# Will this change to a Trainium2 kernel pass its check?

The kernel runs 3 model parts in a row (starcoder3, gmlpb, pe) on the 8 cores of one Trainium2 chip. It is written with Tile and Bass and kept as a source tree under src/, which a build step joins into one file. The check builds it, runs it in the instruction-level simulator with the race detector on, and compares the outputs with a reference. The source before the change passes.

## The change

~~~diff
--- a/src/common/exchange.py
+++ b/src/common/exchange.py
@@ -1,10 +1,11 @@
 from contextlib import contextmanager
-from concourse import mybir
+from concourse import bass, mybir
 from concourse.libnrt import PhysicalAddress, get_dma_mask_from_physical, logical_to_physical_core_id
 from src.common.kern import CORES, EVERYONE
 class Meeting:
-    def __init__(self, k, cc):
-        self.k, self.cc, self.turn = k, cc, 0
+    def __init__(self, k, cc, refills):
+        self.k, self.cc, self.turn, self.sources = k, cc, 0, []
+        self.local = None if refills else cc.sems[-1]
     def to_root(self, out, pieces):
         sem = self.cc.sems[self.turn]
         self.turn += 1
@@ -13,29 +14,36 @@
             places = [logical_to_physical_core_id(arm.logical - rank + r, arm.node_id_4) for r in range(CORES)]
             root = PhysicalAddress.from_phys(places[0], node_id=arm.node_id_4)
             masks = [get_dma_mask_from_physical(place, places[0]) for place in places]
-            target = dict(remote_sem=sem, pid=root.pnc, routing_id=root.rid, dma_engine_mask=masks[rank])
+            moves = []
             for piece, rows in pieces:
-                self.cc.remote_dma(piece(rank), rows, **target)
+                moves.append(([bass.Src(rows)], [bass.Dst(piece(rank), rid=root.rid, pnc=root.pnc, write_sem=sem.sem)]))
+            self.cc.remote_dma_fused([bass.RemoteDMATransfer(dma_engine_mask=masks[rank], pieces=moves)])
             if rank == 0:
-                arrivals = sum(bin(mask).count("1") for mask in masks) * len(pieces)
-                self.cc.wait_inc(sem, arrivals, acquire=[out])
-    def exchange(self, out, mine, whole=None, **pattern):
+                self.cc.wait_inc(sem, sum(bin(mask).count("1") for mask in masks), acquire=[out])
+    def exchange(self, out, mine, source=None, **pattern):
         sem = self.cc.sems[self.turn]
         self.turn += 1
-        n = self.cc.remote_dma_broadcast_einops(out, mine, remote_sem=sem, **pattern)
-        self.cc.wait_inc(sem, n, acquire=[out if whole is None else whole])
+        n = self.cc.remote_dma_broadcast_einops(out, mine, remote_sem=sem, local_sem=self.local, **pattern)
+        self.sources.append(mine if source is None else source)
+        self.cc.wait_inc(sem, n, acquire=[out])
+    def over(self):
+        if self.local:
+            n = len(self.sources) * self.k.nc.gpsimd.remote_dma_broadcast_local_sem_inc
+            self.cc.wait_inc(self.local, n, acquire_for_writing=self.sources)
     def gather(self, out, mine, pattern):
         self.exchange(out, mine, repeat=pattern)
-    def scatter(self, out, mine, pattern):
-        self.exchange(out, mine, rearrange=pattern)
+    def scatter(self, out, mine, pattern, source=None):
+        self.exchange(out, mine, source, rearrange=pattern)
     def gather_turned(self, all_, own):
         self.gather(all_.rearrange("q c b t -> q c (b t)"), own[:].rearrange("q b t -> q (b t)"), "R q f -> S q R f")
     def scatter_rows(self, received, parts):
         self.scatter(received, parts, "R (S p) f -> S (R p) f")
 @contextmanager
-def meeting(k, outs, stream=None, n=None):
-    with k.tc.collective(replica_groups=EVERYONE, shared_outs=outs, sems=n or len(outs), stream=stream) as cc:
-        one = Meeting(k, cc)
+def meeting(k, outs, stream=None, n=None, refills=True):
+    n = n or len(outs)
+    with k.tc.collective(replica_groups=EVERYONE, shared_outs=outs, sems=n + (not refills), stream=stream) as cc:
+        one = Meeting(k, cc, refills)
         yield one
-        assert one.turn == (n or len(outs)), "a semaphore of the meeting is not used"
+        assert one.turn == n, "a semaphore of the meeting is not used"
+        one.over()
 
--- a/src/common/flip.py
+++ b/src/common/flip.py
@@ -13,13 +13,16 @@
     if on_act:
         return k.ACT.mark(k.act.activation(out, in_, ACT.Identity, bias=bias, scale=gain))
     return k.DVE.mark(k.dve.tensor_scalar(out, in_, gain, bias, OP.mult, OP.add))
-def turn_rows(k, own, block, blocks, ready, gain, bias, banks, on_act=False):
+def turn_rows(k, own, block, blocks, ready, gain, bias, banks, on_act=False, tiles=None):
     rows, bank = own.shape[-1], banks.take(k.PE)
     k.PE.wait(ready)
     view, turned = flip(k, bank, [block(b) for b in blocks], k.mem["ident"][:], rows)
     (k.ACT if on_act else k.DVE).wait(turned)
     for i, b in enumerate(blocks):
-        point = affine_copy(k, on_act, own[:, i, :], view[:, i, :], gain(b), bias(b))
+        out, in_ = own[:, i, :], view[:, i, :]
+        if tiles:
+            out, in_ = out.rearrange("q (t p) -> q t p", t=tiles), in_.rearrange("q (p t) -> q t p", t=tiles)
+        point = affine_copy(k, on_act, out, in_, gain(b), bias(b))
     banks.free(point)
     return point
 
--- a/src/common/rows.py
+++ b/src/common/rows.py
@@ -1,7 +1,9 @@
 from concourse import bass
 P, OWN = 128, 16
 def own_rows(k, dram, cols):
-    return dram.rearrange("(t q) f -> t q f", q=P)[:, bass.ds(k.pid * OWN, OWN), cols]
+    return dram.rearrange("(t q) f -> q t f", q=P)[bass.ds(k.pid * OWN, OWN), :, cols]
+def own_tile(k, dram, t):
+    return dram[bass.ds(k.pid * OWN + P * t, OWN), :]
 def natural(by_core, first, n):
     cols = by_core[:, :, OWN * first : OWN * (first + n)]
     return cols.rearrange("q c (t p) -> q t c p", p=OWN)
--- a/src/pe/layer.py
+++ b/src/pe/layer.py
@@ -36,7 +36,7 @@
     k.rest.fill("pe_qkv")
     recv = [m[f"pe_recv{t}"][:] for t in range(TILES)]
     high = [k.rest.output(range(2)), k.rest.output(range(2, 5))]
-    with meeting(k, recv + [m["pe_h2"][:], high[0].all[:], *k.rest.buffers(range(3, 5))]) as meet:
+    with meeting(k, recv + [m["pe_h2"][:], high[0].all[:], *k.rest.buffers(range(3, 5))], refills=False) as meet:
         k.rest.send(meet, range(3, 5))
         attend.run(k, k.rest.pieces(3))
         send_parts(k, meet)
@@ -53,7 +53,7 @@
         meet.gather_turned(m["pe_h2"][:], m["pe_h2_own"])
         owned.base(k, 1, lambda cols: m["pe_x4"][:, cols])
         k.rest.fill("pe_h2")
-    with meeting(k, recv + [high[1].all[:]] + [half[:] for half in halves]) as meet:
+    with meeting(k, recv + [high[1].all[:]] + [half[:] for half in halves], refills=False) as meet:
         high[1].send(meet)
         with section(k, "pe_mlp"):
             banks, parts = Ring([0, 1, 2, 3]), Parts(k, Ring([4, 5, 6, 7]))
--- a/src/starcoder3/kv.py
+++ b/src/starcoder3/kv.py
@@ -29,5 +29,5 @@
     m = k.mem
     own = m["sc_v_dup"][:].rearrange("r s d -> r (s d)").rearrange_multi_partition("(t p) f -> t p f", t=TILES)
     meet.scatter(m["sc_k_raw"][:], m["sc_k_dup"][:].rearrange("q s t -> q (s t)"), "R q (S t) -> S q R t")
-    meet.scatter(m["sc_v"][:], own, "R t p (S f) -> S (R p) t f")
+    meet.scatter(m["sc_v"][:], own, "R t p (S f) -> S (R p) t f", source=m["sc_v_dup"][:])
 
--- a/src/starcoder3/layer.py
+++ b/src/starcoder3/layer.py
@@ -23,7 +23,8 @@
     k.stream.send([(name, dmas)] + gm_loads.biases(k))
 def queries(k):
     m = k.mem
-    with meeting(k, [m[f"sc_h{g}"][:] for g in range(LAST + 1)] + [m["sc_k_raw"][:], m["sc_v"][:]]) as meet:
+    outs = [m[f"sc_h{g}"][:] for g in range(LAST + 1)] + [m["sc_k_raw"][:], m["sc_v"][:]]
+    with meeting(k, outs, refills=False) as meet:
         table(k, ACT.Exp)
         warm(k, 28, "start")
         ln1.affine(k)
--- a/src/starcoder3/ln1.py
+++ b/src/starcoder3/ln1.py
@@ -20,7 +20,7 @@
                 x = piece(m[f"sc_x_{i // 2}"][:], i % 2)
                 scaled.append(center_scale(k, piece(n[:], i), x, m["small"][:, 48:50]))
             own, ready = m[f"sc_h_own{g}"], scaled[(tiles.stop - 1) // PIECE]
-            point = turn_rows(k, own, lambda b: block(n[:], b), tiles, ready, gain, bias, banks, on_act=g in (1, 3))
+            point = turn_rows(k, own, lambda b: block(n[:], b), tiles, ready, gain, bias, banks, g in (1, 3), TILES)
             k.over(point, f"sc_h_own{g}")
             first += blocks
         banks.over(k)
--- a/src/starcoder3/loads.py
+++ b/src/starcoder3/loads.py
@@ -1,5 +1,5 @@
-from src.common.rows import own_rows
-from src.starcoder3.config import A, B, P, PIECE, PIECES, TILES, WIDTH
+from src.common.rows import own_rows, own_tile
+from src.starcoder3.config import A, B, P, PIECE, PIECES, WIDTH
 def piece(dram, g):
     return dram[P * PIECE * g : P * PIECE * (g + 1), :].rearrange("(p j) f -> p j f", p=P)
 def whole(k, name, source):
@@ -33,10 +33,9 @@
 def w_down(k, b):
     return whole(k, f"sc_wdown{b}", k.ins["starcoder3_w_down"][P * b : P * b + P, :])
 def residual(k):
-    out, half = [], WIDTH // 2
+    out, x = [], k.ins["starcoder3_x"]
     for c in (A, B):
-        name, rows_ = f"sc_x1{c.name}", slice(16 * c.first, 16 * c.first + c.rows)
-        pairs = [(k.mem[name][:, half * i : half * i + half], k.mem[f"sc_x_{i}"][rows_, :]) for i in range(2)]
-        out.append((name, pairs, "sc_x_0", "sc_x_1"))
+        x1 = k.mem[f"sc_x1{c.name}"]
+        out.append((f"sc_x1{c.name}", [(x1[16 * n : 16 * n + 16, :], own_tile(k, x, t)) for n, t in enumerate(c.tiles)]))
     return out
 
~~~

## Review

This listing is so that the users of Meeting, own_rows, turn_rows and residual can be followed.

~~~text
$ grep -rnE 'meeting\(|own_rows|turn_rows|residual|\.scatter|\.gather|\.exchange\(|scatter_rows|to_root' src
src/starcoder3/down.py:15:        meet.scatter_rows(k.mem[f"sc_{which}_recv{t}"][:], k.mem[f"sc_{which}_part{t}"][:])
src/starcoder3/down.py:19:    residual = [(shifted(k, c.rows, 16 * c.first, ROWS), m[f"sc_x1{c.name}"][:, cols]) for c in CHUNKS]
src/starcoder3/down.py:20:    psum, summed = add_parts(k, bank, received, ROWS, residual)
src/starcoder3/layer.py:13:from src.starcoder3 import attend, down, kv, ln1, loads, q, residual, up
src/starcoder3/layer.py:26:    with meeting(k, [m[f"sc_h{g}"][:] for g in range(LAST + 1)] + [m["sc_k_raw"][:], m["sc_v"][:]]) as meet:
src/starcoder3/layer.py:37:    k.stream.send(loads.residual(k))
src/starcoder3/layer.py:41:        residual.add_bias(k, c, "b_o")
src/starcoder3/layer.py:47:    with meeting(k, outs) as meet:
src/starcoder3/layer.py:51:            residual.collect_piece(k, A, j, woven.banks)
src/starcoder3/layer.py:60:        residual.norm(k, A)
src/starcoder3/layer.py:66:        residual.turn_and_send(k, A, meet, BANKS["turn_a"], last_pieces)
src/starcoder3/layer.py:72:        residual.add_bias(k, A, "b_down")
src/starcoder3/layer.py:77:        residual.turn_and_send(k, B, meet, BANKS["turn_b"])
src/starcoder3/layer.py:79:        residual.add_bias(k, B, "b_down")
src/starcoder3/layer.py:90:            residual.collect_piece(k, B, j, sums)
src/starcoder3/layer.py:92:    residual.norm(k, B)
src/starcoder3/layer.py:102:    with meeting(k, [m[f"sc_low_recv{t}"][:] for t in range(TILES)]) as meet:
src/starcoder3/kv.py:31:    meet.scatter(m["sc_k_raw"][:], m["sc_k_dup"][:].rearrange("q s t -> q (s t)"), "R q (S t) -> S q R t")
src/starcoder3/kv.py:32:    meet.scatter(m["sc_v"][:], own, "R t p (S f) -> S (R p) t f")
src/starcoder3/loads.py:1:from src.common.rows import own_rows
src/starcoder3/loads.py:9:    return [(f"sc_x_{i}", [(k.mem[f"sc_x_{i}"][:], own_rows(k, x, slice(half * i, half * i + half)))]) for i in range(2)]
src/starcoder3/loads.py:35:def residual(k):
src/starcoder3/attend.py:49:        meet.scatter_rows(k.mem[f"sc_recv{t}"][:], k.mem[f"sc_part{t}"][:])
src/starcoder3/ln1.py:2:from src.common.flip import flip, turn_rows
src/starcoder3/ln1.py:23:            point = turn_rows(k, own, lambda b: block(n[:], b), tiles, ready, gain, bias, banks, on_act=g in (1, 3))
src/starcoder3/ln1.py:39:        meet.gather_turned(k.mem[f"sc_h{g}"][:], k.mem[f"sc_h_own{g}"])
src/starcoder3/residual.py:2:from src.common.flip import turn_rows
src/starcoder3/residual.py:32:        points.append(turn_rows(k, out, lambda b: block(n[:], b), blocks, ready[i], gain, bias, banks, on_act=i == 0))
src/starcoder3/residual.py:42:        meet.gather_turned(k.mem[f"sc_h2{name}{half}"][:], k.mem[f"sc_h2{name}_own{half}"])
src/pe/owned.py:2:from src.common.flip import turn_rows
src/pe/owned.py:37:        point = turn_rows(k, own, block, blocks, scaled[g], gain, bias, turns, on_act=g == 1)
src/pe/layer.py:17:        meet.scatter_rows(k.mem[f"pe_recv{t}"][:], k.mem[f"pe_part{t}"][:])
src/pe/layer.py:23:    with meeting(k, [m["pe_h"][:], y1.all[:]]) as meet:
src/pe/layer.py:28:        meet.gather_turned(m["pe_h"][:], m["pe_h_own"])
src/pe/layer.py:39:    with meeting(k, recv + [m["pe_h2"][:], high[0].all[:], *k.rest.buffers(range(3, 5))]) as meet:
src/pe/layer.py:53:        meet.gather_turned(m["pe_h2"][:], m["pe_h2_own"])
src/pe/layer.py:56:    with meeting(k, recv + [high[1].all[:]] + [half[:] for half in halves]) as meet:
src/pe/enter.py:1:from src.common.flip import flip, turn_rows
src/pe/enter.py:19:            points.append(turn_rows(k, own, block, range(4), ready, *shifted, banks, on_act=half == 1))
src/common/flip.py:16:def turn_rows(k, own, block, blocks, ready, gain, bias, banks, on_act=False):
(56 lines in all)
~~~

ln1.py line 23 fills the own tiles. Hazards open so far: row order, sc_x1 destination bytes, reuse of exchange sources, local and arrival counts. Does config define tiles for A and B?

~~~text
$ cat -n src/starcoder3/config.py | sed -n '1,60p'
1	P = 128
2	TOKENS, WIDTH, HIDDEN, CORES = 640, 3072, 6144, 8
3	HEADS, DIM = 3, 128
4	SCALE = 0.088388348
5	KT = WIDTH // P
6	TILES, WINDOW_TILES = 5, 4
7	UP_BLOCKS = HIDDEN // CORES // P
8	PIECE = 6
9	PIECES = KT // PIECE
10	GROUPS = (5, 5, 5, 5, 4)
11	LAST = len(GROUPS) - 1
12	HALF = KT // 2
13	COLS = WIDTH // 512
14	ROWS = 16 * TILES
15	class Chunk:
16	    def __init__(self, name, first, n):
17	        self.name, self.first, self.n = name, first, n
18	        self.size, self.rows = P * n, 16 * n
19	        self.tiles = range(first, first + n)
20	        self.cols = slice(P * first, P * first + self.size)
21	        self.at = slice(first, first + n)
22	A, B = Chunk("A", 0, 2), Chunk("B", 2, 3)
23	CHUNKS = (A, B)
24	def piece(rows, g):
25	    return rows[:, P * PIECE * g : P * PIECE * (g + 1)]
26	def block(rows, b):
27	    return piece(rows, b // PIECE).rearrange("r (p j) -> r j p", j=PIECE)[:, b % PIECE, :]
28	def group_of(groups):
29	    return [(g, i) for g, n in enumerate(groups) for i in range(n)]
~~~

The earlier lines did not show where sc_x1, sc_x, sc_h_own, the dup tiles, the part tiles or the pe tiles lie. Which lines of src/ place or release them?

~~~text
$ grep -rnE 'sc_x1|sc_x_|sc_h_own|sc_k_dup|sc_v_dup|pe_part|pe_h2_own|def hold|def over|def output' src
src/starcoder3/down.py:19:    residual = [(shifted(k, c.rows, 16 * c.first, ROWS), m[f"sc_x1{c.name}"][:, cols]) for c in CHUNKS]
src/starcoder3/down.py:25:    x1 = m[f"sc_x1{chunk.name}"]
src/starcoder3/kv.py:13:                product = k.pe.matmul(out, m[f"sc_h_own{g}"][:, i, :], w, start=False, stop=which == 1 and kt == KT - 1)
src/starcoder3/kv.py:22:        done = k.ACT.mark(k.act.copy(m["sc_v_dup"][:].rearrange("r (g n) d -> r g n d", g=2), values))
src/starcoder3/kv.py:23:        k.over(done, "sc_v_dup", PSUM)
src/starcoder3/kv.py:25:        dup = m["sc_k_dup"][:].rearrange("q (g n) t -> q g n t", g=2)
src/starcoder3/kv.py:27:        k.over(done, "sc_k_dup", TURNED)
src/starcoder3/kv.py:30:    own = m["sc_v_dup"][:].rearrange("r s d -> r (s d)").rearrange_multi_partition("(t p) f -> t p f", t=TILES)
src/starcoder3/kv.py:31:    meet.scatter(m["sc_k_raw"][:], m["sc_k_dup"][:].rearrange("q s t -> q (s t)"), "R q (S t) -> S q R t")
src/starcoder3/plan.py:10:        at(f"sc_x1{c.name}", [c.rows, WIDTH], BF16, s + 6144 * i, ("start", "end"))
src/starcoder3/plan.py:49:    at("sc_x_0", [ROWS, WIDTH // 2], BF16, RC, ("start", "sc_ln1"))
src/starcoder3/plan.py:50:    at("sc_x_1", [ROWS, WIDTH // 2], BF16, RB + 4 * SLOT, ("start", "sc_ln1"))
src/starcoder3/plan.py:54:        at(f"sc_h_own{g}", [128, n, ROWS], BF16, own, ("start", "sc_kv"))
src/starcoder3/plan.py:58:    at("sc_k_dup", [128, 8, ROWS], BF16, RC + 2 * SLOT + 4352, ("start", "sc_kv"))
src/starcoder3/plan.py:59:    at("sc_v_dup", [ROWS, 8, 128], BF16, RC + 3 * SLOT, ("start", "sc_kv"))
src/starcoder3/rest.py:46:    def output(self, tiles):
src/starcoder3/rest.py:51:            return k.mem[f"sc_x1{chunk.name}"][first : first + 16, :]
src/starcoder3/loads.py:9:    return [(f"sc_x_{i}", [(k.mem[f"sc_x_{i}"][:], own_rows(k, x, slice(half * i, half * i + half)))]) for i in range(2)]
src/starcoder3/loads.py:38:        name, rows_ = f"sc_x1{c.name}", slice(16 * c.first, 16 * c.first + c.rows)
src/starcoder3/loads.py:39:        pairs = [(k.mem[name][:, half * i : half * i + half], k.mem[f"sc_x_{i}"][rows_, :]) for i in range(2)]
src/starcoder3/loads.py:40:        out.append((name, pairs, "sc_x_0", "sc_x_1"))
src/starcoder3/ln1.py:12:        row_stats(k, [lambda i=i: m[f"sc_x_{i // 3}"][:, 512 * (i % 3) : 512 * (i % 3) + 512] for i in range(6)], stats, mv)
src/starcoder3/ln1.py:20:                x = piece(m[f"sc_x_{i // 2}"][:], i % 2)
src/starcoder3/ln1.py:22:            own, ready = m[f"sc_h_own{g}"], scaled[(tiles.stop - 1) // PIECE]
src/starcoder3/ln1.py:24:            k.over(point, f"sc_h_own{g}")
src/starcoder3/ln1.py:39:        meet.gather_turned(k.mem[f"sc_h{g}"][:], k.mem[f"sc_h_own{g}"])
src/starcoder3/residual.py:8:    x1, row = k.mem[f"sc_x1{chunk.name}"], k.ins["starcoder3_" + name][:].unsqueeze(0)
src/starcoder3/residual.py:12:    x1, stats = m[f"sc_x1{chunk.name}"], m["small"][0:rows, 16 + 6 * j : 22 + 6 * j]
src/starcoder3/residual.py:25:    x1, n, mv = k.mem[f"sc_x1{chunk.name}"], k.mem[f"sc_n2{chunk.name}"], k.mem["small"][:, 52:54]
src/pe/owned.py:35:        own, blocks = m["pe_h2_own"][:, 4 * g : 4 * g + 4, :], range(4 * g, 4 * g + 4)
src/pe/owned.py:39:    k.over(list(last.values()), "pe_h2_own")
src/pe/layer.py:17:        meet.scatter_rows(k.mem[f"pe_recv{t}"][:], k.mem[f"pe_part{t}"][:])
src/pe/layer.py:45:        k.rest.fill("pe_parts")
src/pe/layer.py:53:        meet.gather_turned(m["pe_h2"][:], m["pe_h2_own"])
src/pe/mlp.py:24:            parts.group(f"pe_part{t}", m[f"pe_part{t}"][:, cols], pairs, ready)
src/pe/plan.py:18:    at("pe_h2_own", [128, KT, ROWS], BF16, places["h2own"] + 1792, ("pe_mid", "pe_mid"))
src/pe/plan.py:33:        at(f"pe_part{t}", [128, WIDTH], BF16, RA + 12800 + 2048 * t, ("pe_att", "pe_mlp"))
src/pe/attend.py:29:        parts.group(f"pe_part{t}", m[f"pe_part{t}"][:, cols], pairs, mixed[t])
src/schedule.py:19:GAPS |= {"pe_norm": 1, "pe_h": 5, "pe_qkv": 2, "pe_parts": 1, "pe_h2": 4}
src/common/kern.py:41:    def over(self, points, *names):
(44 lines in all)
~~~

Config line 19 defines tiles for both chunks, so residual indices are defined. At which bytes do sc_x1A, sc_x1B, sc_x_0, sc_h_own, the dup tiles and others lie?

~~~text
$ cat -n src/starcoder3/plan.py | sed -n '1,76p'
1	from src.common.kern import BF16, F32
2	from src.starcoder3.config import A, B, CHUNKS, COLS, GROUPS, HALF, HEADS, KT, P, PIECE, PIECES, ROWS, TILES, TOKENS, UP_BLOCKS, WIDTH
3	SLOT = 6144
4	RA, RB, RC, RD, RE, RF, S = 0, 31232, 61952, 92672, 129536, 147968, 166400
5	def place(k, s):
6	    at = k.mem.place
7	    weights(at)
8	    first_norm(at)
9	    for i, c in enumerate(CHUNKS):
10	        at(f"sc_x1{c.name}", [c.rows, WIDTH], BF16, s + 6144 * i, ("start", "end"))
11	    s += 12288
12	    at("sc_bias_kv", [1, 512], BF16, s, ("start", "sc_kv"))
13	    places = {"bias0": s, "att": s + 4096, "mix": s + 16640, "h2own": s + 20480, "end": s + 24320}
14	    attention(at, places)
15	    for h in range(2):
16	        at(f"sc_h2A_own{h}", [128, HALF, A.rows], BF16, places["bias0"] + 2048 + 768 * h, ("sc_collectA", "sc_upA"))
17	        own = places["end"] + 3200 if h else places["h2own"] + 2560
18	        at(f"sc_h2B_own{h}", [128, HALF, B.rows], BF16, own, ("sc_collectA", "sc_upA"))
19	        at(f"sc_h2A{h}", [128, 8, HALF, A.rows], BF16, RA + 6400 * h, ("sc_collectA", "sc_upA"))
20	        at(f"sc_h2B{h}", [128, 8, HALF, B.rows], BF16, RA + 12800 + 9216 * h, ("sc_collectA", "sc_upB"))
21	    at("sc_hidA", [128, UP_BLOCKS, 256], BF16, places["att"], ("sc_upA", "gm_1"))
22	    at("sc_hidB", [128, UP_BLOCKS, 384], BF16, places["att"] + 3072, ("sc_upA", "pe_in"))
23	    at("sc_n2A", [A.rows, WIDTH], BF16, RB, ("sc_collectA", "sc_collectA"))
24	    at("sc_n2B", [48, WIDTH], BF16, RB + SLOT, ("sc_collectA", "sc_upA"))
25	    for t in range(TILES):
26	        at(f"sc_part{t}", [128, WIDTH], BF16, RB + SLOT * t, ("sc_att", "sc_att" if t < 2 else "sc_collectA"))
27	        at(f"sc_recv{t}", [128, WIDTH], BF16, RC + SLOT * t, ("sc_att", "sc_collectA"))
28	        at(f"sc_low_part{t}", [128, 512], BF16, RB + SLOT * t, ("sc_upB", "gm_0"))
29	        at(f"sc_low_recv{t}", [128, 512], BF16, RC + SLOT * t, ("sc_upA", "gm_0"))
30	        at(f"sc_high_part{t}", [128, 512 * (COLS - 1)], BF16, RB + SLOT * t + 1024, ("gm_0", "pe_in"))
31	        at(f"sc_high_recv{t}", [128, 512 * (COLS - 1)], BF16, RD + 5120 * t, ("gm_0", "end"))
32	    at("sc_affine", [128, 4, KT], F32, places["end"] + 2560, ("start", "sc_upA"))
33	    at("vec_rows1", [128, 128], BF16, places["end"] + 2944, ("start", "sc_upA"))
34	    at("sc_affine_raw", [4 * PIECES, P * PIECE], BF16, RC + 4 * SLOT + 1280, ("start", "sc_ln1"))
35	    at("sc_y0", [ROWS, 512], BF16, places["end"], ("gm_0", "end"))
36	    return places
37	def weights(at):
38	    for g in range(4):
39	        at(f"sc_wk{g}", [128, 6, 256], BF16, RB + SLOT * g, ("start", "sc_kv"))
40	        at(f"sc_wv{g}", [128, 6, 256], BF16, RB + SLOT * g + 3072, ("start", "sc_kv"))
41	        at(f"sc_wq{g}", [128, 6, 384], BF16, RE + 4608 * g, ("start", "sc_q"))
42	        at(f"sc_wup{g}", [128, 6, 768], BF16, RD + 9216 * g, ("sc_att" if g == 3 else "start", "sc_upB"))
43	    for h in range(HEADS):
44	        at(f"sc_wo{h}", [128, WIDTH], BF16, RF + SLOT * h, ("start", "sc_collectA"))
45	    for b in range(UP_BLOCKS):
46	        base, first = (RE, "sc_att") if b < 3 else (RF, "sc_upA")
47	        at(f"sc_wdown{b}", [128, WIDTH], BF16, base + SLOT * (b % 3), (first, "gm_1"))
48	def first_norm(at):
49	    at("sc_x_0", [ROWS, WIDTH // 2], BF16, RC, ("start", "sc_ln1"))
50	    at("sc_x_1", [ROWS, WIDTH // 2], BF16, RB + 4 * SLOT, ("start", "sc_ln1"))
51	    at("sc_n", [ROWS, WIDTH], BF16, RC + SLOT, ("start", "sc_ln1"))
52	    own, slots = RC + 2 * SLOT, (RA, RA + 6400, RA + 12800, RA + 22016, RD + 27648)
53	    for g, n in enumerate(GROUPS):
54	        at(f"sc_h_own{g}", [128, n, ROWS], BF16, own, ("start", "sc_kv"))
55	        at(f"sc_h{g}", [128, 8, n, ROWS], BF16, slots[g], ("start", "sc_q"))
56	        own += 160 * n
57	    at("sc_k_rows", [ROWS, 256], BF16, RC + 2 * SLOT + 3840, ("start", "sc_kv"))
58	    at("sc_k_dup", [128, 8, ROWS], BF16, RC + 2 * SLOT + 4352, ("start", "sc_kv"))
59	    at("sc_v_dup", [ROWS, 8, 128], BF16, RC + 3 * SLOT, ("start", "sc_kv"))
60	    at("sc_rot_raw", [128, 2, TILES, 64], BF16, RC + 3 * SLOT + 2048, ("start", "sc_ln1"))
61	    at("vec_rows0", [128, 128], BF16, RC + 3 * SLOT + 4608, ("start", "sc_q"))
62	    at("sc_k_raw", [128, 8, ROWS], BF16, RC + 4 * SLOT, ("start", "sc_q"))
63	def attention(at, places):
64	    s = places["att"]
65	    at("sc_q", [128, HEADS, TOKENS], BF16, s, ("sc_q", "sc_att"))
66	    at("sc_kT", [128, TOKENS], BF16, s + 3840, ("sc_q", "sc_att"))
67	    at("sc_v", [128, TILES, 128], BF16, s + 5120, ("sc_kv", "sc_att"))
68	    for i in range(3):
69	        at(f"sc_p{i}", [128, 512], BF16, s + 6400 + 1024 * i, ("sc_att", "sc_att"))
70	        at(f"sc_pT{i}", [128, 512], BF16, s + 9472 + 1024 * i, ("sc_att", "sc_att"))
71	        at(f"sc_raw{i}", [128, 384], BF16, s + 6400 + 768 * i, ("sc_q", "sc_q"))
72	    for i in range(4):
73	        at(f"sc_turn{i}", [128, 384], BF16, s + 8704 + 768 * i, ("sc_q", "sc_q"))
74	    at("sc_mix", [128, HEADS, TOKENS], BF16, places["mix"], ("sc_att", "sc_collectA"))
75	    at("sc_cos", [128, TOKENS], BF16, places["h2own"], ("start", "sc_q"))
76	    at("sc_sin", [128, TOKENS], BF16, places["h2own"] + 1280, ("start", "sc_q"))
~~~

The grep named output at line 46 of src/starcoder3/rest.py. Which rows of sc_x1 does it send to the root?

~~~text
$ cat -n src/starcoder3/rest.py | sed -n '1,53p'
1	from src.common.arena import BANKS
2	from src.common.order import Ring, section
3	from src.common.parts import Parts
4	from src.common.root import Output
5	from src.starcoder3 import down
6	from src.starcoder3.config import A, B, COLS, TILES
7	PIECES = COLS - 1
8	class Rest:
9	    def __init__(self, k, gaps):
10	        self.k, self.gaps, self.made, self.sent, self.summed, self.turn = k, gaps, 0, 0, 0, 0
11	    def fill(self, gap):
12	        n = self.gaps[gap]
13	        if not n:
14	            return
15	        k, groups = self.k, range(self.made, min(self.made + n, PIECES * TILES))
16	        if not groups:
17	            return self.sums(n)
18	        self.turn += 1
19	        with section(k, f"sc_rest{self.turn}"):
20	            parts = Parts(k, Ring(BANKS["rest"]), ("act",))
21	            for g in groups:
22	                down.group(k, parts, g // PIECES, 1 + g % PIECES)
23	            parts.banks.over(k)
24	        self.made = groups.stop
25	    def buffers(self, tiles):
26	        return [self.k.mem[f"sc_high_recv{t}"][:] for t in tiles]
27	    def send(self, meet, tiles):
28	        assert tiles.stop * PIECES <= self.made
29	        down.send(self.k, meet, "high", tiles)
30	        self.sent = tiles.stop
31	    def sums(self, n):
32	        k, last = self.k, PIECES if self.sent < TILES else 2 * PIECES
33	        steps = range(self.summed, min(self.summed + n, last))
34	        if not steps or self.sent < A.n:
35	            return
36	        with section(k, f"sc_sums{self.summed}"):
37	            banks = Ring(BANKS["rest"])
38	            for i in steps:
39	                down.high_rows(k, (A, B)[i // PIECES], 1 + i % PIECES, banks)
40	            banks.over(k)
41	        self.summed = steps.stop
42	    def pieces(self, n):
43	        steps = range(self.summed, self.summed + n)
44	        self.summed = steps.stop
45	        return [lambda banks, i=i: down.high_rows(self.k, (A, B)[i // PIECES], 1 + i % PIECES, banks) for i in steps]
46	    def output(self, tiles):
47	        k = self.k
48	        chunk = A if tiles.start < B.first else B
49	        def rows(t):
50	            first = 16 * (t - chunk.first)
51	            return k.mem[f"sc_x1{chunk.name}"][first : first + 16, :]
52	        out = k.outs[0][128 * tiles.start : 128 * tiles.stop, 512:]
53	        return Output(k, f"y0_high{tiles.start}", rows, 512 * COLS, out, tiles, 512)
~~~

The first grep named the meetings in src/pe/layer.py at lines 23, 39 and 56. Which exchanges run in each?

~~~text
$ cat -n src/pe/layer.py | sed -n '1,72p'
1	from src.common.exchange import meeting
2	from src.common.kern import ACT
3	from src.common.order import Ring, section
4	from src.common.parts import Parts
5	from src.common.root import LastOutput, Output
6	from src.common.setup import table
7	from src.gmlpb import rows
8	from src.pe import attend, enter, loads, mlp, owned, qkv
9	from src.pe.config import COLS, TILES
10	def early_loads(k):
11	    k.stream.send([loads.tables(k), loads.w_qkv(k), loads.weights(k, "o")])
12	def late_loads(k):
13	    k.stream.send([loads.repeated(k, "pe_scales", ("ls_a", "ls_m")), loads.repeated(k, "pe_bias", ("b_o", "b_down"))])
14	    k.stream.send([loads.weights(k, "up"), loads.weights(k, "down")])
15	def send_parts(k, meet):
16	    for t in range(TILES):
17	        meet.scatter_rows(k.mem[f"pe_recv{t}"][:], k.mem[f"pe_part{t}"][:])
18	def run(k, before):
19	    m = k.mem
20	    y1 = Output(k, "y1", lambda t: m["gm_y"][16 * t : 16 * t + 16, :], 512, k.outs[1][:, :], range(4))
21	    halves = [m[f"pe_out{j}"] for j in range(COLS)]
22	    y2 = LastOutput(k, halves, lambda t, cols: m[f"pe_y{cols.start // 512}"][16 * t : 16 * t + 16, :], k.outs[2], range(TILES))
23	    with meeting(k, [m["pe_h"][:], y1.all[:]]) as meet:
24	        rows.collect(k, 1, "gm_y")
25	        k.rest.fill("pe_norm")
26	        enter.stats(k)
27	        enter.norm(k)
28	        meet.gather_turned(m["pe_h"][:], m["pe_h_own"])
29	        y1.send(meet)
30	    for one in (*before, y1):
31	        one.write()
32	    k.rest.fill("pe_h")
33	    late_loads(k)
34	    qkv.run(k)
35	    table(k, ACT.Exp)
36	    k.rest.fill("pe_qkv")
37	    recv = [m[f"pe_recv{t}"][:] for t in range(TILES)]
38	    high = [k.rest.output(range(2)), k.rest.output(range(2, 5))]
39	    with meeting(k, recv + [m["pe_h2"][:], high[0].all[:], *k.rest.buffers(range(3, 5))]) as meet:
40	        k.rest.send(meet, range(3, 5))
41	        attend.run(k, k.rest.pieces(3))
42	        send_parts(k, meet)
43	        high[0].send(meet)
44	        owned.base(k, 0, lambda cols: m["gm_y"][0:48, :])
45	        k.rest.fill("pe_parts")
46	        with section(k, "pe_mid"):
47	            sums, turns = Ring([0, 1]), Ring([2, 3])
48	            ready = owned.collect_attention(k, sums)
49	            owned.norm(k, ready, turns)
50	            sums.over(k)
51	            turns.over(k)
52	        table(k, ACT.Gelu_apprx_tanh)
53	        meet.gather_turned(m["pe_h2"][:], m["pe_h2_own"])
54	        owned.base(k, 1, lambda cols: m["pe_x4"][:, cols])
55	        k.rest.fill("pe_h2")
56	    with meeting(k, recv + [high[1].all[:]] + [half[:] for half in halves]) as meet:
57	        high[1].send(meet)
58	        with section(k, "pe_mlp"):
59	            banks, parts = Ring([0, 1, 2, 3]), Parts(k, Ring([4, 5, 6, 7]))
60	            ready = mlp.up(k, banks)
61	            mlp.down(k, parts, ready[-1])
62	            banks.over(k)
63	            parts.banks.over(k)
64	        send_parts(k, meet)
65	        for one in high:
66	            one.write()
67	        for j in range(COLS):
68	            with section(k, f"pe_end{j}"):
69	                k.over(owned.collect_piece(k, 1, j, m[f"pe_y{j}"][:], Ring([j])), f"pe_y{j}")
70	            y2.send(meet, j)
71	    for j in range(COLS):
72	        y2.write(j)
~~~

The change calls remote_dma_fused, RemoteDMATransfer and wait_inc with acquire_for_writing. Which files and lines of the library define them and the local semaphore increment?

~~~text
$ grep -rnE 'def remote_dma|class RemoteDMATransfer|acquire_for_writing|local_sem_inc|def wait_inc|def collective' lib/concourse
(library or docs, not printed)
~~~

The grep pointed to lib/concourse/tile.py lines 629 to 678 for the rules on local semaphores. What may a local semaphore be, and when must sources be named?

~~~text
$ cat -n lib/concourse/tile.py | sed -n '615,694p'
(library or docs, not printed)
~~~

The grep pointed to lib/concourse/tile.py lines 1108 and 1141 for remote_dma and its fused form. How many arrivals does a fused transfer with several pieces give?

~~~text
$ cat -n lib/concourse/tile.py | sed -n '1108,1187p'
(library or docs, not printed)
~~~

The residual load now has two and three transfers; placement lines in starcoder3/plan.py cover this part only. Which pe tiles lie on the sources of the exchanges in src/pe/layer.py?

~~~text
$ cat -n src/pe/plan.py | sed -n '1,42p'
1	from src.common.kern import BF16, F32
2	from src.pe.config import COLS, KT, ROWS, TILES, TOKENS, UP_BLOCKS, WIDTH
3	from src.starcoder3.plan import RA, RC, RD, RE, RF, SLOT
4	def place(k, places):
5	    at, s = k.mem.place, places["att"]
6	    at("pe_wqkv", [128, KT, 384], BF16, RC, ("gm_1", "pe_in"))
7	    at("pe_wo", [128, 1, WIDTH], BF16, RC + 2 * SLOT, ("gm_1", "pe_att"))
8	    at("pe_wup", [128, KT, 512], BF16, RE + 8192, ("pe_in", "pe_mlp"))
9	    at("pe_wdown", [128, UP_BLOCKS, WIDTH], BF16, RF, ("pe_in", "pe_mlp"))
10	    at("pe_scales", [ROWS, 2, WIDTH], BF16, RF + 8192, ("pe_att", "pe_mlp"))
11	    at("pe_bias", [ROWS, 2, WIDTH], BF16, RF + 12288, ("pe_att", "pe_mlp"))
12	    at("pe_rot_raw", [128, 2, TILES, 32], BF16, RC + 2 * SLOT + 4096, ("gm_1", "pe_in"))
13	    at("pe_rot_wide", [128, 2, TILES, 128], BF16, RC + 2 * SLOT + 4480, ("gm_1", "pe_in"))
14	    at("pe_cos", [128, TOKENS], BF16, RC + 4 * SLOT, ("gm_1", "pe_in"))
15	    at("pe_sin", [128, TOKENS], BF16, RC + 4 * SLOT + 1024, ("gm_1", "pe_in"))
16	    at("pe_n", [ROWS, 512], BF16, places["h2own"], ("pe_in", "pe_in"))
17	    at("pe_h_own", [128, KT, ROWS], BF16, places["h2own"] + 1024, ("pe_in", "pe_in"))
18	    at("pe_h2_own", [128, KT, ROWS], BF16, places["h2own"] + 1792, ("pe_mid", "pe_mid"))
19	    at("pe_h", [128, 8, KT, ROWS], BF16, RA, ("pe_in", "pe_in"))
20	    at("pe_h2", [128, 8, KT, ROWS], BF16, RA + 6144, ("pe_mid", "pe_mlp"))
21	    at("pe_q", [128, TOKENS], BF16, s, ("pe_in", "pe_att"))
22	    at("pe_k", [128, TOKENS], BF16, s + 768, ("pe_in", "pe_att"))
23	    at("pe_v", [128, TILES, 128], BF16, s + 1536, ("pe_in", "pe_att"))
24	    for i in range(3):
25	        at(f"pe_raw{i}", [128, TOKENS], BF16, s + 7680 + 768 * i, ("pe_in", "pe_in"))
26	        at(f"pe_p{i}", [128, TOKENS], BF16, s + 7680 + 768 * i, ("pe_att", "pe_att"))
27	        at(f"pe_pT{i}", [128, TOKENS], BF16, s + 9984 + 768 * i, ("pe_att", "pe_att"))
28	    for i in range(4):
29	        turn = s + 9984 + 768 * i if i < 3 else places["mix"] + 768
30	        at(f"pe_turn{i}", [128, TOKENS], BF16, turn, ("pe_in", "pe_in"))
31	    at("pe_mix", [128, TOKENS], BF16, places["mix"], ("pe_att", "pe_att"))
32	    for t in range(TILES):
33	        at(f"pe_part{t}", [128, WIDTH], BF16, RA + 12800 + 2048 * t, ("pe_att", "pe_mlp"))
34	        at(f"pe_recv{t}", [128, WIDTH], BF16, RA + 18944 + 2048 * t, ("pe_att", "pe_mlp"))
35	    at("pe_x4", [ROWS, WIDTH], F32, RA + 25088, ("pe_mid", "pe_mlp"))
36	    at("pe_t", [ROWS, WIDTH], F32, RD + 25600, ("pe_mid", "pe_mlp"))
37	    at("pe_n2", [ROWS, WIDTH], BF16, RD + 29696, ("pe_mid", "pe_mid"))
38	    at("pe_hid", [128, UP_BLOCKS, TOKENS], BF16, places["mix"] + 768, ("pe_mlp", "pe_mlp"))
39	    for j in range(COLS):
40	        at(f"pe_y{j}", [ROWS, 512], BF16, RD + 31744 + 1024 * j, ("pe_mlp", "end"))
41	        at(f"pe_out{j}", [128, TILES, 512], BF16, RA + 3072 * j, ("pe_mlp", "end"))
42	    assert COLS == 2
~~~

The library text read in tile.py (lines 632 to 646) says that a send without local_sem is given a completion semaphore from a small set of Tile's own, where it is held until the send before it on the same semaphore is done; with local_sem Tile tracks nothing about the completion, and the kernel announces each send's increment with a wait_inc naming its sources in acquire_for_writing, in the arm that issued it. Still open: ready signal against sources, and fused pieces. The grep of the library pointed to lib/concourse/tile.py line 2266 for collective, whose body is needed for the ready signal. On what does the ready signal wait when the shared outputs overlap the bytes of earlier sources?

~~~text
$ cat -n lib/concourse/tile.py | sed -n '2400,2479p'
(library or docs, not printed)
~~~

tile.py lines 2422 to 2425 showed that a ready signal is held until the arrivals announced so far have come, both on its own collective's slots and on those of the collective before it with the same key, the slots which that one settled left out. The placement lines put sc_v_dup, sc_k_dup and sc_k_rows in one region. How does src/starcoder3/kv.py produce the sent tiles and does anything in it depend on the row order inside the own tiles?

~~~text
$ cat -n src/starcoder3/kv.py | sed -n '1,32p'
1	from src.common.flip import flip
2	from src.common.order import section
3	from src.starcoder3.config import GROUPS, KT, ROWS, TILES, group_of
4	PSUM, TURNED = 6, 7
5	def run(k):
6	    m = k.mem
7	    with section(k, "sc_kv"):
8	        psum = k.bank(PSUM)[0:ROWS, :]
9	        k.pe.matmul(psum, m["ones"][0:1, 0:ROWS], m["sc_bias_kv"][:], start=True, stop=False)
10	        for kt, (g, i) in enumerate(group_of(GROUPS)):
11	            for which, name in enumerate("kv"):
12	                w, out = m[f"sc_w{name}{kt // 6}"][:, kt % 6, :], psum[:, 256 * which : 256 * which + 256]
13	                product = k.pe.matmul(out, m[f"sc_h_own{g}"][:, i, :], w, start=False, stop=which == 1 and kt == KT - 1)
14	        product = k.PE.mark(product)
15	        rows = m["sc_k_rows"]
16	        k.DVE.wait(product)
17	        copied = k.DVE.mark(k.dve.tensor_copy(rows[:], psum[:, 0:256]))
18	        k.PE.wait(copied)
19	        view, turned = flip(k, TURNED, [rows[:, 128 * g : 128 * g + 128] for g in range(2)], m["ident"][:], ROWS)
20	        values = psum[:, 256:512].rearrange("r (g d) -> r g d", g=2).unsqueeze(2).to_broadcast([ROWS, 2, 4, 128])
21	        k.ACT.wait(product, copied)
22	        done = k.ACT.mark(k.act.copy(m["sc_v_dup"][:].rearrange("r (g n) d -> r g n d", g=2), values))
23	        k.over(done, "sc_v_dup", PSUM)
24	        k.DVE.wait(turned)
25	        dup = m["sc_k_dup"][:].rearrange("q (g n) t -> q g n t", g=2)
26	        done = k.DVE.mark(k.dve.tensor_copy(dup, view.unsqueeze(2).to_broadcast([128, 2, 4, ROWS])))
27	        k.over(done, "sc_k_dup", TURNED)
28	def send(k, meet):
29	    m = k.mem
30	    own = m["sc_v_dup"][:].rearrange("r s d -> r (s d)").rearrange_multi_partition("(t p) f -> t p f", t=TILES)
31	    meet.scatter(m["sc_k_raw"][:], m["sc_k_dup"][:].rearrange("q s t -> q (s t)"), "R q (S t) -> S q R t")
32	    meet.scatter(m["sc_v"][:], own, "R t p (S f) -> S (R p) t f")
~~~

Open: the last meeting has no successor. tile.py lines 660 to 665 say that a slot's last wait must execute, because the rings are reset once more by the first send of the kernel's next run; Bacc's refusal of a REBASE ahead of the wait leaves out the next run's. They do not show what the simulator does with an unexecuted last wait. The question left for the check is whether this open point and the fused root sends hold.

## Verdict

1. Row order: own_rows now loads row q*5+t. turn_rows with TILES turns "q (p t)" back into "(t p)" in sc_h_own, so kv.py line 13 and the gathers see the old order. Closed.
2. Residual: sc_x1 rows now come from the input, row pid*16+128t, at 16n of c.tiles (config.py line 19), the rows expected at rest.py lines 50 and 51. Closed.
3. Sources: Tile's own completion semaphores guarded them; now one wait at the end names them. In queries, plan.py lines 52 to 59 put them in RC+12288 to RC+20480, apart from the outs of lines 55, 62 and 67. sc_recv lies there next, but its ready signal is held for the arrivals announced on the slots of the collective before it with the same key, the slots which that one settled left out (tile.py lines 2422 to 2425). In pe, parts lie at RA+12800 to RA+18944, recv from RA+18944, pe_h2 at RA+6144, pe_out up to RA+6144. Likely closed; sc_high_part outlives its printed life, but no placement of pe/plan.py lies in RB.
4. Count: each write_sem of a fused transfer gains one per engine of its mask (tile.py lines 1156 and 1157), matching the new sum if the pieces' shared semaphore stands there once. Its piece limits were not read: open.
5. The last local wait has no successor and may not execute, though tile.py lines 660 and 661 say that a slot's last wait must, since the next run's first send resets the rings; line 665 excepts only Bacc's refusal for that run. Open, weighing most, likely harmless.

Forecast: passes.

## The check

~~~text
tile_stack_starcoder3_gmlpb_pe.py: 50 modules, 1864 lines
Relative error of output 0 in the simulator: 5.286e-03
Relative error of output 1 in the simulator: 7.846e-03
Relative error of output 2 in the simulator: 8.315e-03
1 passed
~~~

## What the pass rests on

The check passed with relative errors 5.286e-03, 7.846e-03 and 8.315e-03, which closes the open points for this run without showing why. The question now is whether the turn back to tile order in turn_rows is what keeps output 0 correct after the changed row load.

The changed own_rows loads x with row 5*q+t, q being the row inside the 16 owned rows of tile t. The TILES argument in src/starcoder3/ln1.py makes turn_rows write sc_h_own in t, q order again. That order is what the v scatter splits with "(t p) f", what the gathers hand on, and what the residual rows follow. Without the argument the columns of sc_h_own stay in q, t order: all waits, counts and bytes are the same, but tokens are exchanged and output 0 should be wrong.

~~~diff
--- a/src/starcoder3/ln1.py
+++ b/src/starcoder3/ln1.py
@@ -20,7 +20,7 @@
                 x = piece(m[f"sc_x_{i // 2}"][:], i % 2)
                 scaled.append(center_scale(k, piece(n[:], i), x, m["small"][:, 48:50]))
             own, ready = m[f"sc_h_own{g}"], scaled[(tiles.stop - 1) // PIECE]
-            point = turn_rows(k, own, lambda b: block(n[:], b), tiles, ready, gain, bias, banks, g in (1, 3), TILES)
+            point = turn_rows(k, own, lambda b: block(n[:], b), tiles, ready, gain, bias, banks, g in (1, 3))
             k.over(point, f"sc_h_own{g}")
             first += blocks
         banks.over(k)
~~~

Wrong values: the build and the run should finish without a race or a deadlock, and the relative error of output 0 should rise far above 5.286e-03, likely to the order of 0.1 or more.

~~~text
tile_stack_starcoder3_gmlpb_pe.py: 50 modules, 1864 lines
Relative error of output 0 in the simulator: 5.937e-01
Relative error of output 1 in the simulator: 6.879e-01
Relative error of output 2 in the simulator: 6.950e-01
E   AssertionError: relative error 5.937391e-01 > 2e-2 in output 0
E   assert 0.5937390823629495 < 0.02
1 failed
~~~

## Why

With own_rows in src/common/rows.py changed, sc_x_0 and sc_x_1 hold row q of the core's 16 rows of tile t at row 5*q+t. turn_rows, given TILES in src/starcoder3/ln1.py, writes the columns of the sc_h_own tiles tile by tile again, the order in which kv.py splits sc_v_dup and the new residual load fills sc_x1A and sc_x1B. With only that argument removed, the run finished, but the relative error of output 0 rose from 5.286e-03 to 5.937e-01. The runs do not isolate the new residual load, the local semaphore, its closing wait_inc or the fused sends to the root. To carry away: the outputs held where the columns of the sc_h_own tiles stood tile by tile, and failed where they stood row by row while their users stayed unchanged.

Read before the verdict: src/starcoder3/config.py:1-60, src/starcoder3/plan.py:1-76, src/starcoder3/rest.py:1-53, src/pe/layer.py:1-72, lib/concourse/tile.py:615-694, lib/concourse/tile.py:1108-1187, src/pe/plan.py:1-42, lib/concourse/tile.py:2400-2479, src/starcoder3/kv.py:1-32.
